# Will this change to a Trainium2 kernel pass its check?

The kernel runs 3 model parts in a row (ast, sdxl, stablelm) on the 8 cores of one Trainium2 chip. It is written with Tile and Bass and kept as a source tree under src/, which a build step joins into one file. The check builds it, runs it in the instruction-level simulator with the race detector on, and compares the outputs with a reference. The source before the change passes.

## The change

~~~diff
--- a/src/ast/attention.py
+++ b/src/ast/attention.py
@@ -33,7 +33,7 @@
         qkv.keys_queries(s, banks, source, weight, cfg.HEADS, lambda *which: cols.head_bias(i, *which), beside)
     with Section(env, f"a{i}_values") as s:
         banks = Banks(env)
-        beside = iter([lambda: None, lambda: [near() for near in Attention(s, banks, ()).near()]])
+        beside = iter([lambda: [near() for near in Attention(s, banks, ()).near()]])
         qkv.values(s, banks, source, weight, cfg.HEADS, cols.value_bias(i), beside)
     heads.exchange(env, cfg.HEADS)
     with Section(env, f"a{i}_attention") as s:
--- a/src/ast/config.py
+++ b/src/ast/config.py
@@ -6,7 +6,7 @@
 HEADS = WIDTH // HEAD // FOUR
 MINE = HEADS * HEAD
 HIDDEN = 3072 // FOUR // PART
-WARM, WARM_FAR, WARM_UP, WARM_OUT, WARM_NORM, WARM_SUM = (6, 0), (4, 1), 15, 6, 8, 4
+WARM, WARM_FAR, WARM_UP, WARM_OUT, WARM_NORM, WARM_SUM = (12, 0), (4, 1), 15, 6, 8, 4
 GATHER_WAVES = 3
 EPS = "eps5"
 ALL = ("core_a", "core_b", "hbm")
--- /dev/null
+++ b/src/common/fold.py
@@ -0,0 +1,29 @@
+from src.common.arena import Buffer
+from src.common.shapes import ALU, BF16, PART
+WIDTH = 960
+def buffers(first, last):
+    return [Buffer(f"folding{i}", [PART, WIDTH], BF16, first, last) for i in (0, 1)]
+class Fold:
+    def __init__(self, env, weight, folded, gain, bias):
+        self.env, self.weight, self.folded, self.gain, self.bias = env, weight, folded, gain, bias
+        self.unique, self.blocks = folded.shape[1], weight.shape[1]
+    def calls(self, s, cols):
+        vector, width = self.env.nc.vector, cols.stop - cols.start
+        def scaled(out, k, *needs):
+            return s.do("dve", vector.tensor_scalar, out=out, in0=self.weight[:, k, cols], scalar1=self.gain(k), scalar2=None, op0=ALU.mult, needs=needs)
+        def fold(k):
+            out, again = self.folded[:, k, cols], k + self.unique
+            if again >= self.blocks:
+                return scaled(out, k)
+            part = self.env.tile(f"folding{k % 2}")[:, :width]
+            needs = (scaled(part, again),)
+            return s.do("dve", vector.scalar_tensor_tensor, out=out, in0=self.weight[:, k, cols], scalar=self.gain(k), in1=part, op0=ALU.mult, op1=ALU.add, needs=needs)
+        return [lambda k=k: fold(k) for k in range(self.unique)]
+    def columns(self, s, out, at, count):
+        for b in range(count):
+            cols = slice(at + b * PART, at + (b + 1) * PART)
+            token = s.accumulate(out[:, b : b + 1], [(self.weight[:, k, cols], self.bias[:, k : k + 1]) for k in range(self.blocks)], mark=b == count - 1)
+        return token
+    def row(self, s, out, cols):
+        return s.accumulate(out, [(self.bias[:, k : k + 1], self.weight[:, k, cols]) for k in range(self.blocks)])
+
--- a/src/common/follow.py
+++ b/src/common/follow.py
@@ -25,30 +25,21 @@
             places, tokens = self.norm.turn(self.normed, ks, banks, applied[i])
             self.norm.spread(ks, places, tokens, banks, self.columns, self.gain, self.bias, self.pick)
 class FollowRounded(Follow):
-    def __init__(self, env, x, y, *rest, **more):
-        super().__init__(env, x, *rest, **more)
-        self.y, self.pieces = y, []
+    def __init__(self, env, x, y, normed, work, eps, columns, wave, total, pick=slice(None)):
+        super().__init__(env, x, normed, work, eps, columns, wave, None, None, pick)
+        self.y, self.repeated, self.pieces = y, total - x.shape[1], []
     def added(self, at, size, token):
         here = self.y[:, at : at + size]
         rounded = self.s.do("act", self.env.nc.scalar.copy, here, self.x[:, at : at + size], needs=(token,))
         self.norm.stats(here, rounded)
         self.pieces.append((at, size))
     def apply(self, at, end):
-        tokens = []
-        if at < self.width:
-            stop = min(end, self.width)
-            tokens.append(self.norm.apply(self.normed[:, at:stop], self.y[:, at:stop]))
-            self.first = self.first or tokens[0]
-        if end > self.width:
-            start, out = max(at, self.width), self.env.nc.vector.tensor_copy
-            tokens.append(self.s.do("dve", out, self.normed[:, start:end], self.normed[:, start - self.width : end - self.width], needs=(self.first,)))
-        return tokens
+        return [self.norm.apply(self.normed[:, at:end], self.y[:, at:end])]
     def end(self):
-        self.first, repeated = None, self.normed.shape[1] - self.width
         for i, (at, size) in enumerate(self.pieces):
-            if at + size <= repeated:
+            if at + size <= self.repeated:
                 self.norm.again(i)
-            elif at < repeated:
-                self.norm.stats(self.y[:, at:repeated])
+            elif at < self.repeated:
+                self.norm.stats(self.y[:, at : self.repeated])
         super().end()
 
--- a/src/common/mlp.py
+++ b/src/common/mlp.py
@@ -27,9 +27,10 @@
         rounds = [range(depth)] if first else source.rounds()
         begun = None if first else lambda: s.env.stream.signal(go)
         products.run(s, banks, source.tokens, jobs[first : first + BANKS], rounds, begun=begun)
-def down(s, banks, hidden, weight, depth, shares, turn):
+def down(s, banks, hidden, weight, depth, shares, turn, beside=()):
     env = s.env
     env.nc.scalar.preload_act_table_set(SOFTMAX_TABLE)
+    per = -(-len(beside) // sum(shares.waves))
     for c in range(sum(shares.waves)):
         bank = (turn + c) % BANKS
         def done(made, bank=bank, c=c):
@@ -38,6 +39,8 @@
             banks.release(bank, 1, s.do(engine, copy, shares.part(c), src, needs=(made,)))
         job = Job(weight, slice(c * PART, (c + 1) * PART), bank, done)
         products.run(s, banks, hidden.block, [job], [range(depth)], lambda k: hidden.ready[k])
+        for call in beside[c * per : (c + 1) * per]:
+            call()
 SOFTMAX_TABLE = "natural_log_exp_and_others"
 assert TOKENS == FOUR * SHARD
 
--- a/src/common/norm.py
+++ b/src/common/norm.py
@@ -38,7 +38,10 @@
         s, nc, done = self.s, self.env.nc, [None, None]
         for i, k in enumerate(ks):
             src, needs = places[k][:, pick], (tokens[i % 2],)
-            if i % 2:
+            if gain is None:
+                engine, copy = (("dve", nc.vector.tensor_copy), ("act", nc.scalar.copy))[i % 2]
+                done[i % 2] = s.do(engine, copy, out(k), src, needs=needs)
+            elif i % 2:
                 done[1] = s.do("act", nc.scalar.activation, out(k), src, ACT.Identity, bias=bias(k), scale=gain(k), needs=needs)
             else:
                 done[0] = s.do("dve", nc.vector.tensor_scalar, out=out(k), in0=src, scalar1=gain(k), scalar2=bias(k), op0=ALU.mult, op1=ALU.add, needs=needs)
--- a/src/main.py
+++ b/src/main.py
@@ -3,7 +3,7 @@
 from src.ast import config as ast_config
 from src.ast import layer as ast_layer
 from src.ast import plan as ast_plan
-from src.common import consts, heads, mlp, units
+from src.common import consts, fold, heads, mlp, units
 from src.common.arena import Arena, Buffer
 from src.common.env import Env
 from src.common.exchange import Exchange
@@ -27,6 +27,7 @@
         *consts.buffers(FIRST, LAST),
         *heads.buffers(FIRST, LAST),
         *units.buffers(FIRST, LAST),
+        *fold.buffers("s.fold", "s.up"),
         *(Buffer(f"work{i}", [PART, WORK], F32, FIRST, LAST) for i in (0, 1)),
         *ast_plan.buffers(),
         *sdxl_plan.buffers(),
@@ -41,7 +42,7 @@
         s_cols, l_cols = sdxl_weights.Vectors(env), stablelm_weights.Vectors(env)
         work = {
             **ast_layer.stages(env, lambda: sdxl_layer.first_norm(env, s_cols)),
-            **sdxl_layer.stages(env, s_cols, lambda: stablelm_layer.first_norm(env, l_cols)),
+            **sdxl_layer.stages(env, s_cols, lambda: stablelm_layer.first_norm(env, l_cols), lambda s: stablelm_layer.fold(env, s, l_cols)),
             **stablelm_layer.stages(env, l_cols),
         }
         schedule.run(env, work, {**ast_layer.loads(env), **sdxl_layer.loads(env), **stablelm_layer.loads(env)})
--- a/src/schedule.py
+++ b/src/schedule.py
@@ -1,7 +1,7 @@
 STAGES = (
     ["setup", "a0.norm", "a.vectors", "a0.qkv", "a0.attn", "s.vectors", "l.vectors", "a0.out", "a0.mnorm", "a0.up", "a0.down", "a0.sum"]
-    + ["a1.norm", "s.memory", "s.columns", "a1.qkv", "a1.attn", "s.source", "a1.out", "a1.mnorm", "a1.up", "a1.down", "a1.sum"]
-    + ["s.norm", "s.heads", "l.tables", "s.qkv", "s.attn", "s.out", "a.publish", "s.cross", "s.cout", "s.mnorm", "s.up", "a.store", "s.down", "s.sum"]
+    + ["a1.norm", "s.memory", "s.columns", "a1.qkv", "a1.attn", "s.source", "a1.out", "a1.mnorm", "a1.up", "a1.down", "s.fold", "a1.sum"]
+    + ["s.norm", "s.heads", "l.tables", "s.qkv", "s.attn", "s.out", "a.publish", "s.cross", "s.cout", "a.store", "s.mnorm", "s.up", "s.down", "s.sum"]
     + ["l.norm", "s.publish", "l.qkv", "l.attn", "l.out", "l.end"]
 )
 FIRST, LAST = STAGES[0], STAGES[-1]
--- a/src/sdxl/attention.py
+++ b/src/sdxl/attention.py
@@ -1,27 +1,51 @@
 from src.common import heads, qkv, rows
 from src.common.banks import Banks
+from src.common.fold import Fold
 from src.common.follow import FollowRounded
 from src.common.mixed import Mixed
 from src.common.quad import Quad
+from src.common.heads import SCALE
 from src.common.section import Section
 from src.common.units import Attention
 from src.sdxl import config as cfg, cross
+KEYS_QUERIES, VALUES = slice(0, 2 * cfg.MINE), slice(2 * cfg.MINE, 3 * cfg.MINE)
 def columns(env):
-    return Quad(env, "s.1", cfg.COLS, cfg.GATHER_WAVES, merged=True)
+    return Quad(env, "s.1", cfg.UNIQUE, cfg.FIRST_WAVES, merged=True)
 def follow(env, cols, before):
     quad, (x, y) = columns(env), before
-    return FollowRounded(env, x, y, env.tile("s.n1")[:], "work0", cfg.EPS, quad.mine, quad.size, lambda k: cols.col("g_a", k), lambda k: cols.col("b_a", k))
+    return FollowRounded(env, x, y, env.tile("s.n1")[:], "work0", cfg.EPS, quad.mine, quad.size, cfg.WIDTH)
 def gather(env):
     columns(env).send()
-def attend(env):
-    source, weight = columns(env), env.tile("s.wqkv")
+def folded(env, cols):
+    return Fold(env, env.tile("s.wqkv")[:], env.tile("s.wfold")[:], lambda k: cols.col("g_a", k), env.tile("s.bias16")[:])
+def fold(env, cols):
+    with Section(env, "s_fold") as s:
+        for call in folded(env, cols).calls(s, KEYS_QUERIES):
+            call()
+def biases(s, banks, fold):
+    vector, columns, row = s.env.nc.vector, s.env.tile("s.kqbias"), s.env.tile("s.vbias")
+    out = banks.flat(6)[:, : cfg.HEADS]
+    made = fold.columns(s, out, KEYS_QUERIES.start, cfg.HEADS)
+    s.do("dve", vector.tensor_copy, columns[:, 0, :], out, needs=(made,))
+    token = s.do("dve", vector.tensor_scalar_mul, columns[:, 1, :], out, SCALE)
+    out = banks.flat(7)[:1, : cfg.MINE]
+    s.do("dve", vector.tensor_copy, row[:], out, needs=(fold.row(s, out, VALUES),))
+    s.need("act", token)
+    s.need("dve", token)
+    return lambda block, part, scaled: columns[part, int(scaled), block : block + 1]
+def attend(env, cols):
+    source, weight = columns(env), env.tile("s.wfold")
     with Section(env, "s_project") as s:
-        banks = Banks(env)
-        s.warm(banks.flat(7), cfg.WARM)
-        qkv.keys_queries(s, banks, source, weight, cfg.HEADS, go="s.qkv")
+        banks, fold = Banks(env), folded(env, cols)
+        bias = biases(s, banks, fold)
+        for call in fold.calls(s, VALUES):
+            call()
+        s.warm(banks.flat(5), cfg.WARM)
+        qkv.keys_queries(s, banks, source, weight, cfg.HEADS, bias, go="s.qkv")
     with Section(env, "s_values") as s:
         banks = Banks(env)
-        qkv.values(s, banks, source, weight, cfg.HEADS, beside=iter([lambda: [near() for near in Attention(s, banks, ()).near()]]))
+        beside = iter([lambda: [near() for near in Attention(s, banks, ()).near()]])
+        qkv.values(s, banks, source, weight, cfg.HEADS, env.tile("s.vbias")[:], beside)
     heads.exchange(env, cfg.HEADS)
     with Section(env, "s_attention") as s:
         Attention(s, Banks(env), Mixed(env, "s", cfg.HEADS).outs()).run(cfg.WARM_FAR, "s.far", 1)
--- a/src/sdxl/config.py
+++ b/src/sdxl/config.py
@@ -3,13 +3,14 @@
 WIDTH = 1280
 NEXT_WIDTH = 2048
 COLS = WIDTH // PART
+UNIQUE = 768 // PART
 MEM = 128
 MEM_COLS = 2048 // PART
 HEADS = WIDTH // HEAD // FOUR
 MINE = HEADS * HEAD
 HIDDEN = 5120 // FOUR // PART
 WARM, WARM_FAR, WARM_UP, WARM_OUT, WARM_NORM, WARM_SUM = 3, (4, 1), 14, 6, 8, 4
-GATHER_WAVES = 5
+GATHER_WAVES, FIRST_WAVES = 5, 3
 EPS = "eps5"
 ALL = ("core_a", "core_b", "hbm")
 SHARDING = {
--- a/src/sdxl/layer.py
+++ b/src/sdxl/layer.py
@@ -12,22 +12,27 @@
     }
 def first_norm(env, cols):
     return attention.follow(env, cols, (env.tile("a.x")[:], env.tile("y0")[:]))
-def stages(env, cols, next_norm):
+def turn(env, cols):
+    cols.turn()
+    first = cols.at["b_a"]
+    env.nc.vector.tensor_copy(env.tile("s.bias16")[:], env.tile("s.cols")[:, first : first + cfg.COLS])
+def stages(env, cols, next_norm, next_fold):
     rows = lambda: (env.tile("y1")[:, : cfg.WIDTH], env.tile("y1.all")[:])
     return {
         "s.vectors": lambda: cols.load(),
-        "s.columns": lambda: cols.turn(),
+        "s.columns": lambda: turn(env, cols),
+        "s.fold": lambda: attention.fold(env, cols),
         "s.memory": lambda: memory.make(env),
         "s.source": lambda: memory.share(env),
         "s.heads": lambda: memory.spread(env),
         "s.norm": lambda: (attention.gather(env), enter(env, env.tile("y0"))),
-        "s.qkv": lambda: attention.attend(env),
+        "s.qkv": lambda: attention.attend(env, cols),
         "s.attn": lambda: attention.send(env),
         "s.out": lambda: attention.out(env, cols),
         "s.cross": lambda: cross.attend(env),
         "s.cout": lambda: cross.out(env, cols),
         "s.mnorm": lambda: mlp.gather(env),
-        "s.up": lambda: mlp.forward(env, cols),
+        "s.up": lambda: mlp.forward(env, cols, next_fold),
         "s.down": lambda: mlp.send(env),
         "s.sum": lambda: mlp.add(env, next_norm()),
         "s.publish": lambda: (publish.gather(env, *rows()), publish.store(env, env.outs[1], *rows())),
--- a/src/sdxl/mlp.py
+++ b/src/sdxl/mlp.py
@@ -13,7 +13,7 @@
     return Follow(env, env.tile("s.x")[:], env.tile("s.n2")[:], "work0", cfg.EPS, columns.mine, columns.size, lambda k: cols.col("g_m", k), lambda k: cols.col("b_m", k))
 def gather(env):
     Quad(env, "s.2", cfg.COLS, cfg.GATHER_WAVES).send()
-def forward(env, cols):
+def forward(env, cols, next_fold):
     source, shares = Quad(env, "s.2", cfg.COLS, cfg.GATHER_WAVES), Shares(env, "s", WAVES)
     per = cfg.HIDDEN // 2
     with Section(env, "s_mlp") as s:
@@ -25,7 +25,7 @@
             jobs.append(Job(env.tile(f"s.wgate{m // per}"), columns, bank, hidden.gelu(m, bank, cols.col("b_gate", m))))
             jobs.append(Job(env.tile(f"s.wup{m // per}"), columns, bank + 1, hidden.gate(m, bank + 1, cols.col("b_up", m))))
         mlp.up(s, banks, source, cfg.COLS, jobs, "s.up")
-        mlp.down(s, banks, hidden, env.tile("s.wdown"), cfg.HIDDEN, shares, 2 * cfg.HIDDEN)
+        mlp.down(s, banks, hidden, env.tile("s.wdown"), cfg.HIDDEN, shares, 2 * cfg.HIDDEN, next_fold(s))
 def send(env):
     Shares(env, "s", WAVES).send()
 def add(env, follow):
--- a/src/sdxl/plan.py
+++ b/src/sdxl/plan.py
@@ -38,11 +38,15 @@
         *cross(),
         Buffer("s.x", [SHARD, cfg.WIDTH], F32, "s.norm", "s.sum"),
         Buffer("s.wqkv", [PART, cfg.COLS, 3 * cfg.MINE], BF16, "a1.up", "s.qkv"),
+        Buffer("s.wfold", [PART, cfg.UNIQUE, 3 * cfg.MINE], BF16, "s.fold", "s.qkv"),
+        Buffer("s.bias16", [PART, cfg.COLS], BF16, "s.columns", "s.qkv"),
+        Buffer("s.kqbias", [PART, 2, cfg.HEADS], F32, "s.qkv", "s.qkv"),
+        Buffer("s.vbias", [1, cfg.MINE], BF16, "s.qkv", "s.qkv"),
         *(Buffer(f"s.wgate{h}", [PART, cfg.COLS, cfg.HIDDEN // 2 * PART], BF16, stage, "s.up") for h, stage in enumerate(("s.out", "s.cross"))),
         *(Buffer(f"s.wup{h}", [PART, cfg.COLS, cfg.HIDDEN // 2 * PART], BF16, stage, "s.up") for h, stage in enumerate(("s.out", "s.cross"))),
         Buffer("s.wdown", [PART, cfg.HIDDEN, cfg.WIDTH], BF16, "s.mnorm", "s.up"),
-        Buffer("s.n1", [SHARD, cfg.WIDTH], BF16, "a1.sum", "s.norm"),
-        *quad.buffers("s.1", cfg.COLS, cfg.GATHER_WAVES, "a1.sum", "s.qkv", "a1.mnorm", merged=True),
+        Buffer("s.n1", [SHARD, cfg.UNIQUE * PART], BF16, "a1.sum", "s.norm"),
+        *quad.buffers("s.1", cfg.UNIQUE, cfg.FIRST_WAVES, "a1.sum", "s.qkv", "a1.mnorm", merged=True),
         *mixed.buffers("s", cfg.HEADS, cfg.WIDTH, "s.qkv", "s.out", ("s.qkv",) * 3),
         Buffer("s.n2", [SHARD, cfg.WIDTH], BF16, "s.cout", "s.mnorm"),
         *quad.buffers("s.2", cfg.COLS, cfg.GATHER_WAVES, "s.cout", "s.up", "s.cross"),
--- a/src/stablelm/attention.py
+++ b/src/stablelm/attention.py
@@ -1,18 +1,32 @@
 from src.common.banks import Banks
+from src.common.fold import Fold
 from src.common.follow import FollowRounded
 from src.common.gathered import Gathered
+from src.common.heads import SCALE
 from src.common.section import Section
-from src.common.shapes import CORES, HEAD, PART, SHARD
+from src.common.shapes import ALU, CORES, HEAD, PART, SHARD
 from src.stablelm import config as cfg
 from src.stablelm.causal import Heads
 from src.stablelm.plan import EARLIEST, MEETINGS, ROWS
 from src.stablelm.project import BLOCKS, Projection
+def columns(env):
+    return Gathered(env, "l", cfg.UNIQUE, cfg.GATHER_WAVES)
 def follow(env, cols, before):
-    columns, (x, y) = Gathered(env, "l", cfg.COLS, cfg.GATHER_WAVES), before
-    gain, bias = (lambda k: cols.col("g_a", k)), (lambda k: cols.col("b_a", k))
-    return FollowRounded(env, x, y, env.tile("l.n")[:], "work1", cfg.EPS, columns.mine, columns.size, gain, bias, slice(1, SHARD, 2))
+    source, (x, y) = columns(env), before
+    return FollowRounded(env, x, y, env.tile("l.n")[:], "work1", cfg.EPS, source.mine, source.size, cfg.WIDTH, slice(1, SHARD, 2))
 def gather(env):
-    Gathered(env, "l", cfg.COLS, cfg.GATHER_WAVES).send(settle=True)
+    columns(env).send(settle=True)
+def folded(env, cols):
+    return Fold(env, env.tile("l.wqkv")[:], env.tile("l.wfold")[:], lambda k: cols.col("g_a", k), env.tile("l.bias16")[:])
+def fold(env, s, cols):
+    return folded(env, cols).calls(s, slice(0, 3 * cfg.MINE))
+def biases(s, banks, cols):
+    env, bias, count = s.env, s.env.tile("l.bias"), 3 * cfg.MINE // PART
+    out, at = banks.flat(7)[:, :count], cols.at["b_k"]
+    made = folded(env, cols).columns(s, out, 0, count)
+    summed = s.do("dve", env.nc.vector.tensor_tensor, out=bias[:], in0=out, in1=env.tile("l.cols")[:, at : at + count], op=ALU.add, needs=(made,))
+    token = s.do("dve", env.nc.vector.tensor_scalar_mul, env.tile("l.qbias")[:], bias[:, BLOCKS : 2 * BLOCKS], SCALE, needs=(summed,))
+    s.need("act", token)
 def share(env):
     y, width = env.tile("y1"), env.tile("s.x").shape[1]
     env.nc.vector.tensor_copy(y[:, width:], y[:, : cfg.WIDTH - width])
@@ -22,8 +36,9 @@
     outs = [mixed[i // 2][i % 2 * HEAD : (i % 2 + 1) * HEAD, :] for i in range(cfg.HEADS)]
     with Section(env, "l_attention") as s:
         banks = Banks(env)
+        biases(s, banks, cols)
         s.warm(banks.flat(0), cfg.WARM)
-        work = Projection(s, banks, cols, Gathered(env, "l", cfg.COLS, cfg.GATHER_WAVES))
+        work = Projection(s, banks, columns(env))
         heads = Heads(s, banks, work.ready, outs)
         work.run([lambda i=i: heads.scores(i) for i in (0, 1)])
         heads.run()
--- a/src/stablelm/config.py
+++ b/src/stablelm/config.py
@@ -1,13 +1,14 @@
 from src.common.shapes import CORES, HEAD, PART
 WIDTH = 2048
 COLS = WIDTH // PART
+UNIQUE = 1280 // PART
 TOKENS = 320
 SENT = 48
 HEADS = 32 // CORES
 MINE = HEADS * HEAD
 TURNED = 16
-WARM = 12
-GATHER_WAVES = 4
+WARM = 4
+GATHER_WAVES = 5
 EPS = "eps6"
 ALL = ("core_a", "core_b", "hbm")
 SHARDING = {
--- a/src/stablelm/layer.py
+++ b/src/stablelm/layer.py
@@ -3,6 +3,8 @@
     return {"l.wqkv": lambda: weights.qkv(env), "l.wo": lambda: weights.out(env)}
 def first_norm(env, cols):
     return attention.follow(env, cols, (env.tile("s.x")[:], env.tile("y1")[:, : env.tile("s.x").shape[1]]))
+def fold(env, s, cols):
+    return attention.fold(env, s, cols)
 def stages(env, cols):
     return {
         "l.vectors": lambda: cols.load(),
--- a/src/stablelm/plan.py
+++ b/src/stablelm/plan.py
@@ -25,15 +25,18 @@
     return [
         *columns.buffers("l", COLUMNS, "l.vectors", "l.tables", "l.qkv"),
         *tables(),
-        Buffer("l.n", [SHARD, cfg.WIDTH], BF16, "s.sum", "l.norm"),
-        *gathered.buffers("l", cfg.COLS, cfg.GATHER_WAVES, cfg.SENT, "s.sum", "l.qkv", "s.down"),
+        Buffer("l.n", [SHARD, cfg.UNIQUE * PART], BF16, "s.sum", "l.norm"),
+        *gathered.buffers("l", cfg.UNIQUE, cfg.GATHER_WAVES, cfg.SENT, "s.sum", "l.qkv", "s.down"),
         Buffer("l.back", [SHARD, CORES, cfg.MINE], BF16, "s.sum", "l.out"),
-        Buffer("l.wqkv", [PART, cfg.COLS, 3 * cfg.MINE], BF16, "s.up", "l.qkv"),
+        Buffer("l.wqkv", [PART, cfg.COLS, 3 * cfg.MINE], BF16, "s.mnorm", "l.qkv"),
+        Buffer("l.wfold", [PART, cfg.UNIQUE, 3 * cfg.MINE], BF16, "s.up", "l.qkv"),
+        Buffer("l.bias16", [PART, cfg.COLS], BF16, "l.tables", "l.qkv"),
+        Buffer("l.bias", [PART, 3 * cfg.MINE // PART], F32, "l.qkv", "l.qkv"),
         Buffer("l.wo", [PART, cfg.COLS, cfg.MINE], BF16, "s.up", "l.out"),
         *(Buffer(f"vt{i}", [PART, cfg.TOKENS], BF16, "l.qkv", "l.qkv") for i in (0, 1)),
         *(Buffer(f"l.flat{i}", [PART, cfg.TOKENS], BF16, "l.qkv", "l.qkv") for i in range(4)),
         *(Buffer(f"l.{n}{i}", [PART, cfg.TOKENS], BF16, "l.qkv", "l.qkv") for i in range(4) for n in ("straight", "crossed")),
-        Buffer("l.qbias", [PART, 2], F32, "l.tables", "l.qkv"),
+        Buffer("l.qbias", [PART, 2], F32, "l.qkv", "l.qkv"),
         *(Buffer(f"l.m{i}", [PART, cfg.TOKENS], BF16, "l.qkv", "l.out") for i in range(cfg.MINE // PART)),
         *(Buffer(f"l.mall{i}", [PART, CORES, cfg.TOKENS], BF16, "s.sum", "l.out") for i in range(cfg.MINE // PART)),
         *(Buffer(f"l.y{b}", [PART, cfg.MINE], BF16, "l.out", "l.end") for b, _ in enumerate(ROWS)),
--- a/src/stablelm/project.py
+++ b/src/stablelm/project.py
@@ -8,8 +8,8 @@
 BLOCKS = cfg.MINE // PART
 ORDER = (("k", 0), ("q", 0), ("k", 1), ("q", 1), ("v", 0), ("v", 1))
 class Projection:
-    def __init__(self, s, banks, cols, source):
-        self.s, self.env, self.banks, self.cols, self.source = s, s.env, banks, cols, source
+    def __init__(self, s, banks, source):
+        self.s, self.env, self.banks, self.source = s, s.env, banks, source
         self.ready = {}
     def run(self, scores):
         *most, final = self.source.rounds()
@@ -27,13 +27,13 @@
             call()
     def product(self, bank, part, begin, end):
         kind, j = ORDER[bank]
-        at, weight = "kqv".index(kind) * cfg.MINE + j * PART, self.env.tile("l.wqkv")
+        at, weight = "kqv".index(kind) * cfg.MINE + j * PART, self.env.tile("l.wfold")
         pairs = [(weight[:, k, at : at + PART], self.source.tokens(k, slice(0, SPAN))) for k in part]
         return self.s.accumulate(self.banks.flat(bank)[:, :WIDE], pairs, (), begin, end, end)
     def rotate(self, kind, j, bank, made):
         s, env, nc, n = self.s, self.env, self.env.nc, cfg.TOKENS
         flat, straight, crossed = (env.tile(f"l.{name}{bank}") for name in ("flat", "straight", "crossed"))
-        bias, scale = (self.cols.col("b_k", j), 1.0) if kind == "k" else (env.tile("l.qbias")[:, j : j + 1], SCALE)
+        bias, scale = (env.tile("l.bias")[:, j : j + 1], 1.0) if kind == "k" else (env.tile("l.qbias")[:, j : j + 1], SCALE)
         out = s.do("act", nc.scalar.activation, flat[:], self.banks.flat(bank)[:, :n], ACT.Identity, bias=bias, scale=scale, needs=(made,))
         self.banks.release(bank, 1, out)
         along = s.do("dve", nc.vector.tensor_tensor, out=straight[:], in0=flat[:], in1=env.tile("l.cos")[:], op=ALU.mult, needs=(out,))
@@ -50,7 +50,7 @@
     def values(self, j, bank, made):
         s, env, nc, n = self.s, self.env, self.env.nc, cfg.TOKENS
         vt, out = env.tile(f"vt{j}")[:, :n], self.banks.flat(bank)[:, : len(ROWS) * PART].rearrange("p (b c) -> p b c", c=PART)
-        flat = s.do("act", nc.scalar.activation, vt, self.banks.flat(bank)[:, :n], ACT.Identity, bias=self.cols.col("b_v", j), needs=(made,))
+        flat = s.do("act", nc.scalar.activation, vt, self.banks.flat(bank)[:, :n], ACT.Identity, bias=env.tile("l.bias")[:, 2 * BLOCKS + j : 2 * BLOCKS + j + 1], needs=(made,))
         def follow():
             for b, (at, size) in enumerate(ROWS):
                 turned = s.matmul(out[:size, b, :], vt[:, at : at + size], env.tile("ident")[:], needs=(flat,), mark=b == len(ROWS) - 1)
--- a/src/stablelm/rotary.py
+++ b/src/stablelm/rotary.py
@@ -1,6 +1,5 @@
 import numpy as np
 from src.common.consts import NEVER
-from src.common.heads import SCALE
 from src.common.shapes import ALU, BF16, F32, HEAD, PART, SHARD, blocks
 from src.stablelm import config as cfg
 from src.stablelm.plan import EARLIEST, WINDOW
@@ -32,7 +31,7 @@
 def tables(env, cols):
     cols.turn()
     nc, angles, turned, raw = env.nc, env.tile("l.angles"), env.tile("l.turned"), env.tile("l.raw")
-    nc.vector.tensor_scalar_mul(env.tile("l.qbias")[:], env.tile("l.cols")[:, cols.at["b_q"] : cols.at["b_q"] + 2], SCALE)
+    nc.vector.tensor_copy(env.tile("l.bias16")[:], env.tile("l.cols")[:, cols.at["b_a"] : cols.at["b_a"] + cfg.COLS])
     nc.vector.tensor_copy(env.tile("l.odd")[:], env.tile("l.odd.raw")[:])
     nc.vector.tensor_copy(env.tile("l.mask")[:], env.tile("l.masks")[:])
     nc.vector.tensor_copy(env.tile("l.rotate")[:], raw[:, :PART])
~~~

## Review

The diff moves tile lifetimes, adds stage s.fold and moves a.store in STAGES, hunk src/schedule.py. How does schedule.py run stages and loads, and what hangs on the stage order?

~~~text
$ cat -n src/schedule.py | sed -n '1,60p'
1	STAGES = (
2	    ["setup", "a0.norm", "a.vectors", "a0.qkv", "a0.attn", "s.vectors", "l.vectors", "a0.out", "a0.mnorm", "a0.up", "a0.down", "a0.sum"]
3	    + ["a1.norm", "s.memory", "s.columns", "a1.qkv", "a1.attn", "s.source", "a1.out", "a1.mnorm", "a1.up", "a1.down", "a1.sum"]
4	    + ["s.norm", "s.heads", "l.tables", "s.qkv", "s.attn", "s.out", "a.publish", "s.cross", "s.cout", "s.mnorm", "s.up", "a.store", "s.down", "s.sum"]
5	    + ["l.norm", "s.publish", "l.qkv", "l.attn", "l.out", "l.end"]
6	)
7	FIRST, LAST = STAGES[0], STAGES[-1]
8	SIGNALS = ["a0.far", "a0.out", "a0.up", "a1.far", "a1.up", "s.qkv", "s.far", "s.out", "s.up"]
9	LOADS = {
10	    "a0.wqkv": None,
11	    "a0.wo0": "a0.far",
12	    "a0.wo1": "a0.far",
13	    "a0.wup": "a0.far",
14	    "a0.wdown": "a0.far",
15	    "a1.wqkv": "a0.up",
16	    "s.wckv": "a0.up",
17	    "a1.wo0": "a1.far",
18	    "a1.wo1": "a1.far",
19	    "a1.wup": "a1.far",
20	    "a1.wdown": "a1.far",
21	    "s.wqkv": "a1.up",
22	    "s.wo0": "s.qkv",
23	    "s.wo1": "s.far",
24	    "s.wo2": "s.far",
25	    "s.wcq0": "s.far",
26	    "s.wcq1": "s.out",
27	    "s.wco": "s.out",
28	    "s.wgate0": "s.out",
29	    "s.wup0": "s.out",
30	    "s.wgate1": "s.out",
31	    "s.wup1": "s.out",
32	    "s.wdown": "s.up",
33	    "l.wqkv": "s.up",
34	    "l.wo": "s.up",
35	}
36	def run(env, work, loads):
37	    assert set(work) == set(STAGES), set(work) ^ set(STAGES)
38	    assert set(loads) == set(LOADS), set(loads) ^ set(LOADS)
39	    for stage in STAGES:
40	        with env.nc.named_scope(stage):
41	            work[stage]()
42	            for name, go in LOADS.items():
43	                if env.arena.buffers[name].first == stage:
44	                    env.stream.load(name.replace(".", "_"), loads[name](), go)
~~~

schedule.py line 41 runs each stage's work and lines 42-44 then issue loads of buffers whose first stage it is, with the go signal that LOADS names (None for a0.wqkv). Which files define the stream, the arena and Section?

~~~text
$ grep -rnE '^class |^    def |stream\.|arena\.' src/common
src/common/products.py:3:class Job:
src/common/products.py:4:    def __init__(self, weight, cols, bank, done):
src/common/products.py:7:    def operands(self, moving, k):
src/common/products.py:9:class TokenJob(Job):
src/common/products.py:10:    def __init__(self, weight, cols, bank, done, part, seed=None):
src/common/products.py:13:    def operands(self, moving, k):
src/common/norm.py:5:class Norm:
src/common/norm.py:6:    def __init__(self, s, banks, work, eps, rows):
src/common/norm.py:8:    def one(self, column):
src/common/norm.py:10:    def slot(self):
src/common/norm.py:13:    def stats(self, view, *needs):
src/common/norm.py:15:    def again(self, index):
src/common/norm.py:18:    def scale(self):
src/common/norm.py:24:    def apply(self, out, view):
src/common/norm.py:27:    def turn(self, normed, ks, banks, needs):
src/common/norm.py:37:    def spread(self, ks, places, tokens, banks, out, gain, bias, pick):
src/common/section.py:2:class Token:
src/common/section.py:3:    def __init__(self, engine, value):
src/common/section.py:5:class Semaphores:
src/common/section.py:6:    def __init__(self, env, sets=2):
src/common/section.py:9:    def take(self):
src/common/section.py:12:class Section:
src/common/section.py:13:    def __init__(self, env, name):
src/common/section.py:20:    def __enter__(self):
src/common/section.py:25:    def __exit__(self, *error):
src/common/section.py:33:    def need(self, engine, *tokens):
src/common/section.py:38:    def touch(self, engine, aps):
src/common/section.py:41:            if name in self.env.arena.by_tensor:
src/common/section.py:42:                self.tiles[name] = self.env.arena.by_tensor[name]
src/common/section.py:44:    def mark(self, engine, instruction):
src/common/section.py:51:    def do(self, engine, call, *args, needs=(), **kwargs):
src/common/section.py:57:    def matmul(self, out, lhs, rhs, start=True, stop=True, needs=(), mark=False):
src/common/section.py:62:    def accumulate(self, out, pairs, needs=(), start=True, stop=True, mark=True):
src/common/section.py:67:    def warm(self, out, count, needs=()):
src/common/units.py:19:class Attention:
src/common/units.py:20:    def __init__(self, s, banks, outs):
src/common/units.py:23:    def work(self, name, i):
src/common/units.py:25:    def sums(self, i):
src/common/units.py:27:    def queries(self, i, b):
src/common/units.py:29:    def half_score(self, i, b, half):
(141 lines in all)
~~~

The list placed Section, Token and Semaphores in src/common/section.py, with touch and need; the stream and arena bodies were not shown. How are waits and tile dependences formed for Fold's do calls and its needs?

~~~text
$ cat -n src/common/section.py | sed -n '1,75p'
1	ENGINES = ("pe", "act", "dve", "pool")
2	class Token:
3	    def __init__(self, engine, value):
4	        self.engine, self.value = engine, value
5	class Semaphores:
6	    def __init__(self, env, sets=2):
7	        self.sets = [{e: env.tc.alloc_semaphore(f"section{i}_{e}") for e in ENGINES} for i in range(sets)]
8	        self.turn = 0
9	    def take(self):
10	        self.turn += 1
11	        return self.sets[self.turn % len(self.sets)]
12	class Section:
13	    def __init__(self, env, name):
14	        self.env, self.name, self.sems = env, name, env.semaphores.take()
15	        nc = env.nc
16	        self.queues = {"pe": nc.tensor, "act": nc.scalar, "dve": nc.vector, "pool": nc.gpsimd}
17	        self.count, self.seen, self.tiles = dict.fromkeys(ENGINES, 0), {}, {}
18	        self.last = {e: {} for e in ENGINES}
19	        self.open = {e: set() for e in ENGINES}
20	    def __enter__(self):
21	        self.done = {}
22	        self.body = self.env.tc.tile_critical(name=self.name, done=self.done)
23	        self.body.__enter__()
24	        return self
25	    def __exit__(self, *error):
26	        assert error[0] or not any(self.open.values()), f"{self.name}: the last matmul does not count"
27	        for engine in ENGINES:
28	            for name, value in self.last[engine].items():
29	                self.done.setdefault((self.sems[engine], value), []).append(self.tiles[name][:])
30	            if self.count[engine]:
31	                self.done.setdefault((self.sems[engine], self.count[engine]), [])
32	        return self.body.__exit__(*error)
33	    def need(self, engine, *tokens):
34	        for token in tokens:
35	            if token is not None and self.seen.get((engine, token.engine), 0) < token.value:
36	                self.queues[engine].wait_ge(self.sems[token.engine], token.value)
37	                self.seen[engine, token.engine] = token.value
38	    def touch(self, engine, aps):
39	        for ap in aps:
40	            name = getattr(getattr(ap, "tensor", None), "name", None)
41	            if name in self.env.arena.by_tensor:
42	                self.tiles[name] = self.env.arena.by_tensor[name]
43	                self.open[engine].add(name)
44	    def mark(self, engine, instruction):
45	        instruction.then_inc(self.sems[engine], 1)
46	        self.count[engine] += 1
47	        for name in self.open[engine]:
48	            self.last[engine][name] = self.count[engine]
49	        self.open[engine].clear()
50	        return Token(engine, self.count[engine])
51	    def do(self, engine, call, *args, needs=(), **kwargs):
52	        if engine == "pool" and self.count[engine]:
53	            needs = (*needs, Token(engine, self.count[engine]))
54	        self.need(engine, *needs)
55	        self.touch(engine, (*args, *kwargs.values()))
56	        return self.mark(engine, call(*args, **kwargs))
57	    def matmul(self, out, lhs, rhs, start=True, stop=True, needs=(), mark=False):
58	        self.need("pe", *needs)
59	        self.touch("pe", (out, lhs, rhs))
60	        instruction = self.env.nc.tensor.matmul(out, lhsT=lhs, rhs=rhs, start=start, stop=stop)
61	        return self.mark("pe", instruction) if mark else None
62	    def accumulate(self, out, pairs, needs=(), start=True, stop=True, mark=True):
63	        last, token = len(pairs) - 1, None
64	        for i, (lhs, rhs) in enumerate(pairs):
65	            token = self.matmul(out, lhs, rhs, start and i == 0, stop and i == last, needs if i == 0 else (), mark and i == last)
66	        return token
67	    def warm(self, out, count, needs=()):
68	        zeros = self.env.tile("zeros")
69	        for i in range(count):
70	            self.matmul(out, zeros[:, : out.shape[0]], zeros[:, : out.shape[1]], needs=needs, mark=i == count - 1)
~~~

Tiles touched are published in done at exit (lines 27-31). Hazard: l.wqkv loads on signal s.up, raised inside s_mlp, which now reads it on dve; s.wdown shares that. Where do stream and signal live and who waits for loads?

~~~text
$ grep -rnE 'signal\(|def load|wait_ge|wait_op|Stream|def critical|tile_critical|alloc_semaphore|then_inc' src
src/main.py:12:from src.common.stream import Stream
src/main.py:39:        env.exchange, env.stream = Exchange(env), Stream(env, schedule.SIGNALS)
src/sdxl/layer.py:4:def loads(env):
src/sdxl/weights.py:23:    def load(self):
src/common/section.py:7:        self.sets = [{e: env.tc.alloc_semaphore(f"section{i}_{e}") for e in ENGINES} for i in range(sets)]
src/common/section.py:22:        self.body = self.env.tc.tile_critical(name=self.name, done=self.done)
src/common/section.py:36:                self.queues[engine].wait_ge(self.sems[token.engine], token.value)
src/common/section.py:45:        instruction.then_inc(self.sems[engine], 1)
src/common/units.py:88:                self.env.stream.signal(go)
src/common/units.py:109:            self.env.stream.signal(go)
src/common/stream.py:2:class Stream:
src/common/stream.py:5:        self.ring = [env.tc.alloc_semaphore(f"stream{i}") for i in range(RING)]
src/common/stream.py:6:        self.go = env.tc.alloc_semaphore("stream_go")
src/common/stream.py:7:    def signal(self, name):
src/common/stream.py:11:    def load(self, name, loads, go=None):
src/common/stream.py:15:        with self.env.tc.tile_critical(name="load_" + name, done={(arrived, 16 * len(loads)): [t[:] for t in tiles.values()]}):
src/common/stream.py:18:                queue.wait_ge(self.go, self.signals.index(go) + 1)
src/common/stream.py:20:                queue.dma_start(out=view, in_=source).then_inc(arrived, 16)
src/common/mlp.py:28:        begun = None if first else lambda: s.env.stream.signal(go)
src/common/rows.py:19:                env.stream.signal(go)
src/common/consts.py:15:def load(env):
src/common/mixed.py:13:def loads(env, tag, count, source):
src/common/qkv.py:29:    products.run(s, banks, source.tokens, jobs, source.rounds(), beside=beside, begun=go and (lambda: env.stream.signal(go)))
src/ast/layer.py:3:def loads(env):
src/ast/weights.py:21:    def load_first(self):
src/ast/weights.py:26:    def load(self):
src/build.py:158:def load(name):
src/stablelm/layer.py:2:def loads(env):
src/stablelm/weights.py:14:    def load(self):
~~~

src/common/stream.py has ring semaphores, a go semaphore and a critical per load with done = 16 per dma. What queue do loads use, and how big is RING?

~~~text
$ cat -n src/common/stream.py | sed -n '1,30p'
1	RING = 8
2	class Stream:
3	    def __init__(self, env, signals):
4	        self.env, self.turn, self.signals, self.given = env, 0, signals, 0
5	        self.ring = [env.tc.alloc_semaphore(f"stream{i}") for i in range(RING)]
6	        self.go = env.tc.alloc_semaphore("stream_go")
7	    def signal(self, name):
8	        assert self.signals[self.given] == name, (self.signals[self.given], name)
9	        self.env.nc.tensor.sem_inc(self.go, 1)
10	        self.given += 1
11	    def load(self, name, loads, go=None):
12	        queue, arrived = self.env.nc.sync, self.ring[self.turn % RING]
13	        self.turn += 1
14	        tiles = {view.tensor.name: self.env.arena.by_tensor[view.tensor.name] for view, _ in loads}
15	        with self.env.tc.tile_critical(name="load_" + name, done={(arrived, 16 * len(loads)): [t[:] for t in tiles.values()]}):
16	            self.last = self.env.tc.active_crit_inst
17	            if go:
18	                queue.wait_ge(self.go, self.signals.index(go) + 1)
19	            for view, source in loads:
20	                queue.dma_start(out=view, in_=source).then_inc(arrived, 16)
~~~

In Tile, where does a critical decide, per engine or for the whole block, which semaphores it waits on before its body?

~~~text
$ grep -rnE critical lib/concourse
(library or docs, not printed)
~~~

stream.py lines 1-20: loads sit on the sync queue in order, eight ring semaphores, go raised by the tensor queue. The search pointed to tile_rust.pyi line 849. On which engines and for which tiles does a critical body with done wait on entry?

~~~text
$ cat -n lib/concourse/tile_rust.pyi | sed -n '845,920p'
(library or docs, not printed)
~~~

The stub at lines 849-855 gives only the signature and did not say which engines wait on entry. Do the documentation pages say where in a body with done the waits stand, per engine and per tile?

~~~text
$ grep -rnE 'done=|critical.*(wait|engine)|(wait|engine).*critical' docs
(library or docs, not printed)
~~~

The pages do cover it: 02-tile.md of programming-models describes critical sections from line 118 on, and done= from line 135 on. Where precisely does an engine's wait for a loaded tile stand in the body, before its first use or at entry, and what must the kernel order itself?

~~~text
$ cat -n docs/trainium-docs/programming-models/02-tile.md | sed -n '116,172p'
(library or docs, not printed)
~~~

Line 153: with done=, Tile holds an instruction of the body until preceding work on the tensors that it accesses is finished, which covers the load of l.wqkv. Hazards left: bytes shared by new or widened lives, banks 6 and 7 in biases, receive buffers, queue order. Which lives does src/sdxl/plan.py set, notably for s.cols and receive buffers?

~~~text
$ cat -n src/sdxl/plan.py | sed -n '1,60p'
1	from src.common import columns, mixed, quad, shares
2	from src.common.arena import Buffer
3	from src.common.shapes import BF16, CORES, F32, HEAD, PART, SHARD
4	from src.sdxl import config as cfg
5	COLUMNS = 6 * cfg.COLS + 2 * cfg.HIDDEN
6	WAVES = (4, 3, 2, 1)
7	def memory():
8	    each = cfg.WIDTH // CORES
9	    return [
10	        Buffer("s.wckv", [PART, cfg.MEM_COLS, 2 * each], BF16, "a0.up", "s.memory"),
11	        Buffer("s.memr", [PART, cfg.MEM_COLS * PART], BF16, "a0.up", "s.memory"),
12	        Buffer("s.mem", [PART, cfg.MEM_COLS, PART], BF16, "s.memory", "s.memory"),
13	        Buffer("s.kv", [PART, 2 * each], BF16, "s.memory", "a1.out"),
14	        Buffer("s.keys", [PART, CORES, each], BF16, "a0.up", "s.heads"),
15	        Buffer("s.values", [PART, CORES, each], BF16, "a0.up", "s.heads"),
16	        Buffer("s.ck", [HEAD + 1, 2, cfg.COLS, cfg.MEM], BF16, "s.heads", "s.cross"),
17	        Buffer("s.cv", [PART, 2 * cfg.COLS, HEAD + 1], BF16, "s.heads", "s.cross"),
18	    ]
19	def cross():
20	    pairs = cfg.WIDTH // PART
21	    return [
22	        *(Buffer(f"s.wcq{h}", [PART, cfg.COLS, cfg.WIDTH // 2], BF16, stage, "s.cross") for h, stage in enumerate(("s.qkv", "s.out"))),
23	        Buffer("s.wco", [PART, cfg.COLS, cfg.WIDTH], BF16, "s.out", "s.cout"),
24	        Buffer("s.cn", [SHARD, cfg.WIDTH], BF16, "s.out", "s.cross"),
25	        Buffer("s.ch", [PART, cfg.COLS, SHARD], BF16, "s.out", "s.cross"),
26	        Buffer("s.cq", [HEAD + 1, 2, pairs, SHARD], BF16, "s.cross", "s.cross"),
27	        Buffer("s.cneg", [SHARD, 2 * pairs], BF16, "s.cross", "s.cross"),
28	        Buffer("s.cp", [PART, 2, pairs, SHARD], BF16, "s.cross", "s.cross"),
29	        Buffer("s.crinv", [SHARD, 2 * pairs], F32, "s.cross", "s.cross"),
30	        Buffer("s.cmix", [SHARD, 2 * pairs, HEAD], BF16, "s.cross", "s.cross"),
31	        *(Buffer(f"s.cm{h}", [PART, cfg.COLS // 2, SHARD], BF16, "s.cross", "s.cout") for h in (0, 1)),
32	    ]
33	def buffers():
34	    return [
35	        *columns.buffers("s", COLUMNS, "s.vectors", "s.columns", "s.sum"),
36	        *(Buffer(f"s.{n}", [1, cfg.WIDTH], BF16, "s.vectors", "s.sum") for n in ("bo", "bco", "bdown")),
37	        *memory(),
38	        *cross(),
39	        Buffer("s.x", [SHARD, cfg.WIDTH], F32, "s.norm", "s.sum"),
40	        Buffer("s.wqkv", [PART, cfg.COLS, 3 * cfg.MINE], BF16, "a1.up", "s.qkv"),
41	        *(Buffer(f"s.wgate{h}", [PART, cfg.COLS, cfg.HIDDEN // 2 * PART], BF16, stage, "s.up") for h, stage in enumerate(("s.out", "s.cross"))),
42	        *(Buffer(f"s.wup{h}", [PART, cfg.COLS, cfg.HIDDEN // 2 * PART], BF16, stage, "s.up") for h, stage in enumerate(("s.out", "s.cross"))),
43	        Buffer("s.wdown", [PART, cfg.HIDDEN, cfg.WIDTH], BF16, "s.mnorm", "s.up"),
44	        Buffer("s.n1", [SHARD, cfg.WIDTH], BF16, "a1.sum", "s.norm"),
45	        *quad.buffers("s.1", cfg.COLS, cfg.GATHER_WAVES, "a1.sum", "s.qkv", "a1.mnorm", merged=True),
46	        *mixed.buffers("s", cfg.HEADS, cfg.WIDTH, "s.qkv", "s.out", ("s.qkv",) * 3),
47	        Buffer("s.n2", [SHARD, cfg.WIDTH], BF16, "s.cout", "s.mnorm"),
48	        *quad.buffers("s.2", cfg.COLS, cfg.GATHER_WAVES, "s.cout", "s.up", "s.cross"),
49	        Buffer("s.hid", [PART, cfg.HIDDEN, quad.TOKENS], BF16, "s.up", "s.up"),
50	        *shares.buffers("s", WAVES, "s.mnorm", "s.sum"),
51	        Buffer("y1", [SHARD, cfg.NEXT_WIDTH], BF16, "s.sum", "l.attn"),
52	        Buffer("y1.all", [SHARD, CORES - 1, cfg.WIDTH], BF16, "s.sum", "l.attn"),
53	    ]
~~~

plan.py: s.cols lives to s.sum; s.wcq0 shares stage s.qkv; s.wdown is first in s.mnorm, beside the new l.wqkv. Bank and schedule hazards remain. In qkv.py, which banks do keys_queries and values use, and how is bias indexed?

~~~text
$ cat -n src/common/qkv.py | sed -n '1,65p'
1	from src.common import heads, products
2	from src.common.heads import CUTS, HIGH, LOW, SCALE
3	from src.common.products import Job, TokenJob
4	from src.common.shapes import ACT, ALU, HEAD, PART
5	VALUE_BANKS = (6, 7, 5)
6	def evacuate(s, engine, out, src, bias, scale, made):
7	    nc, needs = s.env.nc, (made,)
8	    if engine == "dve" and bias:
9	        return s.do("dve", nc.vector.tensor_scalar, out=out, in0=src, scalar1=bias[0], scalar2=scale, op0=ALU.add, op1=ALU.mult, needs=needs)
10	    if engine == "dve":
11	        return s.do("dve", nc.vector.tensor_scalar_mul, out, src, scale, needs=needs)
12	    if bias:
13	        return s.do("act", nc.scalar.activation, out, src, ACT.Identity, bias=bias[1], scale=scale, needs=needs)
14	    return s.do("act", nc.scalar.mul, out, src, scale, needs=needs)
15	def keys_queries(s, banks, source, weight, count, bias=None, beside=iter(()), go=None):
16	    env = s.env
17	    def job(block):
18	        def done(made):
19	            tokens = []
20	            for n, part in enumerate((LOW, HIGH)):
21	                index, is_query = (2 * block + n) % count, 2 * block + n >= count
22	                out = heads.query(env, index)[:HEAD, :] if is_query else heads.key(env, index)[:HEAD]
23	                engine = ("act", "dve")[index == 0 if is_query else index % 2]
24	                column = bias and [bias(block, part, scaled and is_query) for scaled in (False, True)]
25	                tokens.append(evacuate(s, engine, out, banks.flat(block)[part, : heads.UNIT], column, SCALE if is_query else 1.0, made))
26	            banks.release(block, 1, *tokens)
27	        return Job(weight, slice(block * PART, (block + 1) * PART), block, done)
28	    jobs = [job(block) for block in range(count)]
29	    products.run(s, banks, source.tokens, jobs, source.rounds(), beside=beside, begun=go and (lambda: env.stream.signal(go)))
30	def values(s, banks, source, weight, count, bias=None, beside=iter(())):
31	    env, columns = s.env, slice(2 * count * HEAD, 3 * count * HEAD)
32	    seed = None if bias is None else (env.tile("ones")[:1, :], bias)
33	    def job(block):
34	        bank = VALUE_BANKS[block]
35	        def done(made):
36	            out = env.tile("v")[:, block * count : (block + 1) * count, :HEAD]
37	            src = banks.flat(bank)[:, : count * HEAD].rearrange("p (n e) -> p n e", e=HEAD)
38	            banks.release(bank, 1, s.do("act", env.nc.scalar.copy, out, src, needs=(made,)))
39	        part = slice(block * PART, (block + 1) * PART)
40	        return TokenJob(weight, columns, bank, done, lambda tokens: tokens.rearrange("p s t -> p (s t)")[:, part], seed)
41	    depth = source.size * source.waves
42	    products.run(s, banks, source.tokens, [job(block) for block in range(CUTS)], [range(depth)], beside=beside)
~~~

qkv.py closes banks: jobs use banks 0 to 4 at five heads, values 6, 7, 5 in the next section. Open: order of b_k, b_q, b_v in the columns, life of y0 tiles and users of a.store, arena size rule, receive buffers. What do these names show across src/?

~~~text
$ grep -rnE '"b_[kqv]"|a\.store|y0\.all|"y0"|alloc_sbuf_tensor_at|LIMIT|BYTES|"s\.up"|"s\.down"|"s\.mnorm"|"a1\.down"|def (place|pack)|\* 1024|assert .*(top|size|at|end)' src
src/main.py:22:SBUF_BYTES = 212_800
src/main.py:38:        env.arena = Arena(tc, stack, all_buffers(), STAGES, SBUF_BYTES)
src/sdxl/layer.py:14:    return attention.follow(env, cols, (env.tile("a.x")[:], env.tile("y0")[:]))
src/sdxl/layer.py:23:        "s.norm": lambda: (attention.gather(env), enter(env, env.tile("y0"))),
src/sdxl/layer.py:29:        "s.mnorm": lambda: mlp.gather(env),
src/sdxl/layer.py:30:        "s.up": lambda: mlp.forward(env, cols),
src/sdxl/layer.py:31:        "s.down": lambda: mlp.send(env),
src/sdxl/mlp.py:27:        mlp.up(s, banks, source, cfg.COLS, jobs, "s.up")
src/sdxl/plan.py:41:        *(Buffer(f"s.wgate{h}", [PART, cfg.COLS, cfg.HIDDEN // 2 * PART], BF16, stage, "s.up") for h, stage in enumerate(("s.out", "s.cross"))),
src/sdxl/plan.py:42:        *(Buffer(f"s.wup{h}", [PART, cfg.COLS, cfg.HIDDEN // 2 * PART], BF16, stage, "s.up") for h, stage in enumerate(("s.out", "s.cross"))),
src/sdxl/plan.py:43:        Buffer("s.wdown", [PART, cfg.HIDDEN, cfg.WIDTH], BF16, "s.mnorm", "s.up"),
src/sdxl/plan.py:47:        Buffer("s.n2", [SHARD, cfg.WIDTH], BF16, "s.cout", "s.mnorm"),
src/sdxl/plan.py:48:        *quad.buffers("s.2", cfg.COLS, cfg.GATHER_WAVES, "s.cout", "s.up", "s.cross"),
src/sdxl/plan.py:49:        Buffer("s.hid", [PART, cfg.HIDDEN, quad.TOKENS], BF16, "s.up", "s.up"),
src/sdxl/plan.py:50:        *shares.buffers("s", WAVES, "s.mnorm", "s.sum"),
src/schedule.py:3:    + ["a1.norm", "s.memory", "s.columns", "a1.qkv", "a1.attn", "s.source", "a1.out", "a1.mnorm", "a1.up", "a1.down", "a1.sum"]
src/schedule.py:4:    + ["s.norm", "s.heads", "l.tables", "s.qkv", "s.attn", "s.out", "a.publish", "s.cross", "s.cout", "s.mnorm", "s.up", "a.store", "s.down", "s.sum"]
src/schedule.py:8:SIGNALS = ["a0.far", "a0.out", "a0.up", "a1.far", "a1.up", "s.qkv", "s.far", "s.out", "s.up"]
src/schedule.py:32:    "s.wdown": "s.up",
src/schedule.py:33:    "l.wqkv": "s.up",
src/schedule.py:34:    "l.wo": "s.up",
src/common/section.py:26:        assert error[0] or not any(self.open.values()), f"{self.name}: the last matmul does not count"
src/common/arena.py:12:def place(buffers, stages):
src/common/arena.py:58:        return self.known(self.psum_pool.tile(shape, dtype, name=f"bank{first}", offset=first * BANK_BYTES))
src/common/arena.py:63:BANK_BYTES = 2048
src/common/gathered.py:16:        assert self.size * waves == cols
src/common/quad.py:20:        assert self.size * waves == cols
src/ast/layer.py:9:    rows = lambda: (env.tile("y0")[:], env.tile("y0.all")[:])
src/ast/layer.py:14:        "a.store": lambda: publish.store(env, env.outs[0], *rows()),
src/ast/plan.py:34:        Buffer("y0", [SHARD, cfg.WIDTH], BF16, "a1.sum", "a.store"),
src/ast/plan.py:35:        Buffer("y0.all", [SHARD, CORES - 1, cfg.WIDTH], BF16, "a.publish", "a.store"),
src/build.py:87:            assert isinstance(n.ctx, ast.Load) and n.lineno == n.end_lineno, f"{at}: not supported"
src/build.py:181:    def place(name):
src/stablelm/causal.py:32:    def place(self, i, b):
src/stablelm/project.py:36:        bias, scale = (self.cols.col("b_k", j), 1.0) if kind == "k" else (env.tile("l.qbias")[:, j : j + 1], SCALE)
src/stablelm/project.py:53:        flat = s.do("act", nc.scalar.activation, vt, self.banks.flat(bank)[:, :n], ACT.Identity, bias=self.cols.col("b_v", j), needs=(made,))
src/stablelm/plan.py:29:        *gathered.buffers("l", cfg.COLS, cfg.GATHER_WAVES, cfg.SENT, "s.sum", "l.qkv", "s.down"),
src/stablelm/plan.py:31:        Buffer("l.wqkv", [PART, cfg.COLS, 3 * cfg.MINE], BF16, "s.up", "l.qkv"),
src/stablelm/plan.py:32:        Buffer("l.wo", [PART, cfg.COLS, cfg.MINE], BF16, "s.up", "l.out"),
src/stablelm/weights.py:16:        for name in ("g_a", "b_a", "b_k", "b_q", "b_v"):
(41 lines in all)
~~~

The last result showed the order g_a, b_a, b_k, b_q, b_v in src/stablelm/weights.py line 16, y0 and y0.all ending at a.store, and SBUF_BYTES of 212,800; it did not show arena placement or the exchange code, so those hazards stay open.

## Verdict

1. The change gathers unique blocks and folds repeated weights on dve. Before, Norm.spread applied gain and bias.
2. Load order: l.wqkv now loads after s.mnorm work, behind s.wdown, both with go s.up (schedule.py 32-44). stream.py raises go on the tensor queue. With done=, Tile holds an instruction of the body until preceding work on the tensors that it accesses is finished (02-tile.md line 153); mlp.down follows mlp.up (sdxl/mlp.py 27-28), so no cycle shows.
3. Fold: the combining instruction waits for its part. The next write of that folding tile follows the need of the block in between on dve, which covers the earlier read. s_project writes only VALUES of s.wfold while keys_queries reads the other columns; done (section.py 27-31) orders s_values.
4. Banks: keys_queries uses 0 to 4, bias 6 and 7, warm 5; values reuse 6, 7, 5 in a later section. For l, bank 7 is read before the token act needs; a later PE writer of bank 7 was not read, so this is open, likely ordered through rotate.
5. Values: weights.py 16 gives b_k, b_q, b_v, matching the sum and BLOCKS slice. Bf16 rounding was not measured and stays open.
6. Memory: moving a.store ends y0 and y0.all earlier, while l.wfold and folding live in s.up. arena.place, publish.store's queue and the receive guards were not read; they stay open. Placement weighs most, and likely fits.

Forecast: passes.

## The check

~~~text
tile_stack_ast_sdxl_stablelm.py: 49 modules, 2031 lines
Relative error of output 0 in the simulator: 3.861e-03
Relative error of output 1 in the simulator: 4.842e-03
Relative error of output 2 in the simulator: 5.010e-03
1 passed
~~~

## What the pass rests on

The check printed one pass, with relative errors up to 5.010e-03, which does not show why. The diff's biases in src/stablelm/attention.py has one act need on the dve token. In project.py, does any other act instruction wait on dve before rotate reads l.bias?

~~~text
$ cat -n src/stablelm/project.py | sed -n '10,64p'
10	class Projection:
11	    def __init__(self, s, banks, source):
12	        self.s, self.env, self.banks, self.source = s, s.env, banks, source
13	        self.ready = {}
14	    def run(self, scores):
15	        *most, final = self.source.rounds()
16	        for part in most:
17	            for bank in range(len(ORDER)):
18	                self.product(bank, part, part is most[0], False)
19	        later = {3: [scores[0]], 4: [scores[1]], 6: []}
20	        for bank, (kind, j) in enumerate(ORDER):
21	            made = self.product(bank, final, False, True)
22	            follow = self.values(j, bank, made) if kind == "v" else self.rotate(kind, j, bank, made)
23	            later.setdefault(bank + 1, []).append(follow)
24	            for call in later.get(bank, ()):
25	                call()
26	        for call in later[len(ORDER)]:
27	            call()
28	    def product(self, bank, part, begin, end):
29	        kind, j = ORDER[bank]
30	        at, weight = "kqv".index(kind) * cfg.MINE + j * PART, self.env.tile("l.wfold")
31	        pairs = [(weight[:, k, at : at + PART], self.source.tokens(k, slice(0, SPAN))) for k in part]
32	        return self.s.accumulate(self.banks.flat(bank)[:, :WIDE], pairs, (), begin, end, end)
33	    def rotate(self, kind, j, bank, made):
34	        s, env, nc, n = self.s, self.env, self.env.nc, cfg.TOKENS
35	        flat, straight, crossed = (env.tile(f"l.{name}{bank}") for name in ("flat", "straight", "crossed"))
36	        bias, scale = (env.tile("l.bias")[:, j : j + 1], 1.0) if kind == "k" else (env.tile("l.qbias")[:, j : j + 1], SCALE)
37	        out = s.do("act", nc.scalar.activation, flat[:], self.banks.flat(bank)[:, :n], ACT.Identity, bias=bias, scale=scale, needs=(made,))
38	        self.banks.release(bank, 1, out)
39	        along = s.do("dve", nc.vector.tensor_tensor, out=straight[:], in0=flat[:], in1=env.tile("l.cos")[:], op=ALU.mult, needs=(out,))
40	        def follow():
41	            other = 6 + bank % 2
42	            swapped = s.matmul(self.banks.flat(other)[:, :n], env.tile("l.rotate")[:], flat[:], needs=(out, *self.banks.needs(other)), mark=True)
43	            cross = s.do("dve", nc.vector.tensor_tensor, out=crossed[:], in0=self.banks.flat(other)[:, :n], in1=env.tile("l.sin")[:], op=ALU.mult, needs=(swapped,))
44	            self.banks.release(other, 1, cross)
45	            for i in (0, 1):
46	                rows, slot = slice(i * HEAD, (i + 1) * HEAD), 2 * j + i
47	                dst = heads.query(env, slot)[:HEAD, :n] if kind == "q" else heads.key(env, slot)[:HEAD, :n]
48	                self.ready[kind, slot] = s.do("dve", nc.vector.tensor_tensor, out=dst, in0=straight[rows, :], in1=crossed[rows, :], op=ALU.add, needs=(along, cross))
49	        return follow
50	    def values(self, j, bank, made):
51	        s, env, nc, n = self.s, self.env, self.env.nc, cfg.TOKENS
52	        vt, out = env.tile(f"vt{j}")[:, :n], self.banks.flat(bank)[:, : len(ROWS) * PART].rearrange("p (b c) -> p b c", c=PART)
53	        flat = s.do("act", nc.scalar.activation, vt, self.banks.flat(bank)[:, :n], ACT.Identity, bias=env.tile("l.bias")[:, 2 * BLOCKS + j : 2 * BLOCKS + j + 1], needs=(made,))
54	        def follow():
55	            for b, (at, size) in enumerate(ROWS):
56	                turned = s.matmul(out[:size, b, :], vt[:, at : at + size], env.tile("ident")[:], needs=(flat,), mark=b == len(ROWS) - 1)
57	            whole = cfg.TOKENS // PART
58	            for size, part in ((PART, slice(0, whole)), (cfg.TOKENS % PART, slice(whole, whole + 1))):
59	                places = env.tile("v")[:size, : heads.CUTS * cfg.HEADS, :HEAD].rearrange("p (b n) e -> p b n e", n=cfg.HEADS)
60	                dst = places[:, part, 2 * j : 2 * j + 2, :]
61	                token = s.do("act", nc.scalar.copy, dst, out[:size, part, :].rearrange("p b (n e) -> p b n e", e=HEAD), needs=(turned,))
62	            self.ready["v", j] = token
63	            self.banks.release(bank, 1, token)
64	        return follow
~~~

What exact lines does biases in src/stablelm/attention.py now hold, and what follows the need on act before Projection runs?

~~~text
$ cat -n src/stablelm/attention.py | sed -n '14,50p'
14	def follow(env, cols, before):
15	    source, (x, y) = columns(env), before
16	    return FollowRounded(env, x, y, env.tile("l.n")[:], "work1", cfg.EPS, source.mine, source.size, cfg.WIDTH, slice(1, SHARD, 2))
17	def gather(env):
18	    columns(env).send(settle=True)
19	def folded(env, cols):
20	    return Fold(env, env.tile("l.wqkv")[:], env.tile("l.wfold")[:], lambda k: cols.col("g_a", k), env.tile("l.bias16")[:])
21	def fold(env, s, cols):
22	    return folded(env, cols).calls(s, slice(0, 3 * cfg.MINE))
23	def biases(s, banks, cols):
24	    env, bias, count = s.env, s.env.tile("l.bias"), 3 * cfg.MINE // PART
25	    out, at = banks.flat(7)[:, :count], cols.at["b_k"]
26	    made = folded(env, cols).columns(s, out, 0, count)
27	    summed = s.do("dve", env.nc.vector.tensor_tensor, out=bias[:], in0=out, in1=env.tile("l.cols")[:, at : at + count], op=ALU.add, needs=(made,))
28	    token = s.do("dve", env.nc.vector.tensor_scalar_mul, env.tile("l.qbias")[:], bias[:, BLOCKS : 2 * BLOCKS], SCALE, needs=(summed,))
29	    s.need("act", token)
30	def share(env):
31	    y, width = env.tile("y1"), env.tile("s.x").shape[1]
32	    env.nc.vector.tensor_copy(y[:, width:], y[:, : cfg.WIDTH - width])
33	    env.exchange.swap([[(env.tile("l.back")[:], y[:].rearrange("p (s c) -> p s c", s=CORES))]])
34	def attend(env, cols):
35	    mixed = [env.tile(f"l.m{j}") for j in range(BLOCKS)]
36	    outs = [mixed[i // 2][i % 2 * HEAD : (i % 2 + 1) * HEAD, :] for i in range(cfg.HEADS)]
37	    with Section(env, "l_attention") as s:
38	        banks = Banks(env)
39	        biases(s, banks, cols)
40	        s.warm(banks.flat(0), cfg.WARM)
41	        work = Projection(s, banks, columns(env))
42	        heads = Heads(s, banks, work.ready, outs)
43	        work.run([lambda i=i: heads.scores(i) for i in (0, 1)])
44	        heads.run()
45	def send(env):
46	    env.exchange.gather([(env.tile(f"l.mall{j}")[:], env.tile(f"l.m{j}")[:]) for j in range(BLOCKS)])
47	def out(env):
48	    weight, back, odd = env.tile("l.wo"), env.tile("l.back"), env.tile("l.odd")
49	    with Section(env, "l_out") as s:
50	        banks = Banks(env)
~~~

The lines of project.py answer the question: the needs of lines 37 and 53 name only made, and line 38 follows; attention.py line 29 is the need standing before them on act. Will the kernel fail once line 29 is gone?

The need on act in biases, src/stablelm/attention.py line 29, is the wait that puts the dve writes of l.bias and l.qbias (lines 27 and 28) before the first act reads of them in rotate, project.py line 37, whose needs name just the matmul token. Between the instructions of one body Tile supplies no waits (02-tile.md line 118). The need also carries the order for bank 7, as follow at line 42 waits for out. Without it the first of these reads stands unordered against the write, and the race detector should report l.bias.

~~~diff
--- a/src/stablelm/attention.py
+++ b/src/stablelm/attention.py
@@ -26,7 +26,7 @@
     made = folded(env, cols).columns(s, out, 0, count)
     summed = s.do("dve", env.nc.vector.tensor_tensor, out=bias[:], in0=out, in1=env.tile("l.cols")[:, at : at + count], op=ALU.add, needs=(made,))
     token = s.do("dve", env.nc.vector.tensor_scalar_mul, env.tile("l.qbias")[:], bias[:, BLOCKS : 2 * BLOCKS], SCALE, needs=(summed,))
-    s.need("act", token)
+    token = None
 def share(env):
     y, width = env.tile("y1"), env.tile("s.x").shape[1]
     env.nc.vector.tensor_copy(y[:, width:], y[:, : cfg.WIDTH - width])
~~~

Data race: the race detector should raise RaceCondition between the dve write of l.bias at attention.py line 27 and the act read of it in rotate, project.py line 37, in section l_attention.

~~~text
tile_stack_ast_sdxl_stablelm.py: 49 modules, 2031 lines
E   concourse.bass_interp.WorkerRaceCondition: Worker process crashed during simulation: 1 (exit code 1), 2 (exit code 1), 3 (exit code 1), 4 (exit code 1), 5 (exit code 1), 6 (exit code 1), 7 (exit code 1)
E   Worker 1 raised bass_rust.RaceCondition: Single-core race (core 0)
E   READ(l_bias_27274) without proper synchronization with prior op WRITE(l_bias_27274) which is DVE instruction #330, but this READ is only synchronized with DVE instructions through #328.
E   Prior Instruction I-27372 : DVE TensorTensor wait:S[section0_dve]>=113 out=[dt.float32@l_bias_27274_set:[[6, 128], [1, 6]]] in=[dt.float32@bank6_27273_set+512:[[1024, 128], [1, 6]], dt.float32@l_cols_16787_set+32:[[38, 128], [1, 6]]] op=AluOpType.add  update:S[section0_dve]++1 layer=timed_kernel/l.qkv
E   Current Instruction I-27434 : ACT Activation wait:S[DMAHOSTGEN1_88]>=216 out=[dt.bfloat16@l_flat0_27430_set:[[320, 128], [1, 320]]] in=[dt.float32@bank0_27270_set:[[1024, 128], [1, 320]], dt.float32@l_bias_27274_set:[[6, 128], [1, 1]], 1, 0] func=ActivationFunctionType.Identity  update:S[section0_act]++1 layer=timed_kernel/l.qkv
E   Prior WRITE AP: PhysicalAccessPattern(ap=[[6, 128], [1, 6]], offset=0, dtype=dt.float32, dynamic_ap_info=None, memref='l_bias_27274', memsetref='l_bias_27274_set', shape_register=None, bass_ap=None)
E   Current READ AP: PhysicalAccessPattern(ap=[[6, 128], [1, 1]], offset=0, dtype=dt.float32, dynamic_ap_info=None, memref='l_bias_27274', memsetref='l_bias_27274_set', shape_register=None, bass_ap=None)
E   Shadow view of prior WRITE:2213
E   Shadow view of current READ:2314
E   Prior Instruction Traceback:
E     File "test_sim_stack_ast_sdxl_stablelm.py", line 1161, in test_tile_stack_ast_sdxl_stablelm
E       _rtest()
E     File "test_sim_stack_ast_sdxl_stablelm.py", line 867, in test_tile_stack_ast_sdxl_stablelm
E       _ret = tile_stack_ast_sdxl_stablelm_kernel(tc, ins, outs)
E     File "src/main.py:48, in tile_stack_ast_sdxl_stablelm_kernel
E       schedule__run(env, work, {**ast_layer__loads(env), **sdxl_layer__loads(env), **stablelm_layer__loads(env)})
E     File "src/schedule.py:41, in schedule__run
E       work[stage]()
E     File "src/stablelm/layer.py:13, in <lambda>
E       "l.qkv": lambda: stablelm_attention__attend(env, cols),
E     File "src/stablelm/attention.py:39, in stablelm_attention__attend
E       stablelm_attention__biases(s, banks, cols)
E     File "src/stablelm/attention.py:27, in stablelm_attention__biases
E       summed = s.do("dve", env.nc.vector.tensor_tensor, out=bias[:], in0=out, in1=env.tile("l.cols")[:, at : at + count], op=common_shapes__ALU.add, needs=(made,))
E     File "src/common/section.py:56, in do
E       return self.mark(engine, call(*args, **kwargs))
E   Current Instruction Traceback:
E     File "test_sim_stack_ast_sdxl_stablelm.py", line 1161, in test_tile_stack_ast_sdxl_stablelm
E       _rtest()
E     File "test_sim_stack_ast_sdxl_stablelm.py", line 867, in test_tile_stack_ast_sdxl_stablelm
E       _ret = tile_stack_ast_sdxl_stablelm_kernel(tc, ins, outs)
E     File "src/main.py:48, in tile_stack_ast_sdxl_stablelm_kernel
E       schedule__run(env, work, {**ast_layer__loads(env), **sdxl_layer__loads(env), **stablelm_layer__loads(env)})
E     File "src/schedule.py:41, in schedule__run
E       work[stage]()
E     File "src/stablelm/layer.py:13, in <lambda>
E       "l.qkv": lambda: stablelm_attention__attend(env, cols),
E     File "src/stablelm/attention.py:43, in stablelm_attention__attend
E       work.run([lambda i=i: heads.scores(i) for i in (0, 1)])
E     File "src/stablelm/project.py:22, in run
...
E     File "src/common/section.py:56, in do
E       return self.mark(engine, call(*args, **kwargs))
E   caused by RuntimeError: in instruction I-27434: OpDebugInfo(OpDebugInfoData { op_name: None, tensorizer_id: None, filename: Some("tile_stack_ast_sdxl_stablelm.py"), lineno: Some(143), bass_funcname: Some("common_section__Section.do"), kernel_name: Some("test_tile_stack_ast_sdxl_stablelm:timed_kernel/l.qkv"), 
E   (The other workers' errors are in this exception's `raised`, and on stderr.)
1 failed
~~~

## Why

In section l_attention, biases in src/stablelm/attention.py writes l.bias and l.qbias on dve (lines 27 and 28), and rotate in src/stablelm/project.py reads them on act (line 37), with needs that name just the matmul's token. The need on act at attention.py line 29 supplies the wait for dve. With it the changed kernel passed; with it gone, worker 1 raised RaceCondition: the act read of l.bias was synchronized with dve through #328, while the write was #330. The runs do not isolate the reads of l.qbias, those in values, or the rest of the change, such as placement, load order, the folding tiles or bank 7. In these runs, the act read of l.bias, written by dve in the same section, held with a wait on the dve token and raced without it.

Read before the verdict: src/schedule.py:1-60, src/common/section.py:1-75, src/common/stream.py:1-30, lib/concourse/tile_rust.pyi:845-920, docs/trainium-docs/programming-models/02-tile.md:116-172, src/sdxl/plan.py:1-60, src/common/qkv.py:1-65.
